# Will this change to a Trainium2 kernel pass its check?

The kernel runs 3 model parts in a row (vith, stable3, phimoe) on the 8 cores of one Trainium2 chip. It is written with Tile and Bass and kept as a source tree under src/, which a build step joins into one file. The check builds it, runs it in the instruction-level simulator with the race detector on, and compares the outputs with a reference. The source before the change passes.

## The change

~~~diff
--- a/src/vith/load.py
+++ b/src/vith/load.py
@@ -45,7 +45,7 @@
     for i in range(2):
         load(k, f"w_o{i}", k.t.w_o[:, i * 5 : i * 5 + 5], w[:, i * 5 : i * 5 + 5])
 def third(k):
-    k.sp.wait_ge(k.s.t_mix, 2 * SENT)
-    load(k, "w_up", k.t.w_up[:], k.ins["vith_w_up"].rearrange("(p j) n -> p j n", p=128))
-    load(k, "w_down", k.t.w_down[:], k.ins["vith_w_down"].rearrange("(p j) n -> p j n", p=128))
+    for n, sem, sent in (("w_up", k.s.t_mix, 2), ("w_down", k.s.t_h2, 1)):
+        k.sp.wait_ge(sem, sent * SENT)
+        load(k, n, getattr(k.t, n)[:], k.ins[f"vith_{n}"].rearrange("(p j) n -> p j n", p=128))
 
--- a/src/vith/mlp.py
+++ b/src/vith/mlp.py
@@ -3,12 +3,12 @@
 from src.common.stream import N
 from src.common.types import FN
 from src.vith.config import HID, KT
-from src.vith.norm2 import first_group
+from src.vith.norm2 import BY_ACT, first_group
 def hidden(k, g):
     return (k.t.hid0, k.t.hid1)[g % 2]
 def part(k, m):
     return ((k.t.part0[:], k.s.t_p0), (k.t.part1[:], k.s.t_p1), (k.t.part2[:], k.s.t_p2))[m % 3]
-def up(k, g, u, f, a, d, i=None):
+def up(k, g, u, f, a, i=None, held=None):
     s, T, pe = k.s, k.t, k.pe
     cols = slice(0, 256) if g else slice(i * 128, i * 128 + 128)
     ps = k.pa[a % 2][:, 0, cols]
@@ -18,8 +18,8 @@
         pe.wait_ge(s.ld[N["w_up"] % 16], 16 * (N["w_up"] // 16 + 1))
     pe.wait_ge(s.a_free, max(a - 1, 0))
     for j in range(KT):
-        if g == f == 0 and j in (0, 4):
-            pe.wait_ge(*((s.d_free, d) if j else (s.a_free, a)))
+        if g == f == 0 and j in (0, BY_ACT[i]):
+            pe.wait_ge((s.a_free, s.d_free)[j > 0], held[j > 0])
         tokens = T.all2[:, u, :, j].rearrange("p r i q -> p i r q") if g else first_group(k)[:, j, cols]
         op = pe.matmul(ps, T.w_up[:, j, f::HID], tokens, start=j == 0, stop=j == KT - 1)
     op.then_inc(s.a_full, 1)
--- a/src/vith/norm2.py
+++ b/src/vith/norm2.py
@@ -6,6 +6,7 @@
 from src.common.types import FN, OP
 from src.vith.config import GROUPS
 ROWS = slice(0, 96)
+BY_ACT = (4, 2)
 def part(k, n, cols, after_d):
     k.dve.wait_ge(k.s.d_free, after_d)
     return norm.part(k, n, k.t.x1[:], ROWS, 1280, range(cols.start // 320, cols.stop // 320))
@@ -55,10 +56,10 @@
     pe.wait_ge((s.r_h20, s.r_h20b)[i], GAIN)
     out = first_group(k)[:, :, i * 128 : i * 128 + 128]
     for js, eng, free, full, n, slot in (
-        (range(4), k.act, s.a_free, s.a_full, a, k.pa[a % 2]),
-        (range(4, 10), k.dve, s.d_free, s.d_full, d, k.pd[d % 2]),
+        (range(BY_ACT[i]), k.act, s.a_free, s.a_full, a, k.pa[a % 2]),
+        (range(BY_ACT[i], 10), k.dve, s.d_free, s.d_full, d, k.pd[d % 2]),
     ):
-        place = [slot[:, x // 4, x % 4 * 128 : x % 4 * 128 + 128] for x in range(6)]
+        place = [slot[:, x // 4, x % 4 * 128 : x % 4 * 128 + 128] for x in range(8)]
         pe.wait_ge(free, max(n - 1, 0))
         for ps, j in zip(place, js):
             op = pe.matmul(ps, T.h2r[:, i, j::10], T.eye[:], start=True, stop=True)
--- a/src/vith/order.py
+++ b/src/vith/order.py
@@ -152,21 +152,24 @@
     finish.give_credit(k, g, d)
     return d
 def mlp_groups(k, a, d, y0):
-    held = []
-    for i in range(2):
-        if i:
-            a, d = norm2.first_columns(k, 1, a, d)
+    blocks, held = (a, d), []
+    for i in range(2):
         for f in range(HID):
-            a = mlp.up(k, 0, GROUPS[0], f, a, d, i)
-            if (i, f) in ((0, 2), (1, 1), (1, 3)):
-                weights.combine(k, 4 + i + f // 3)
+            a = mlp.up(k, 0, GROUPS[0], f, a, i, blocks)
+            if i == 0 and f == 2:
+                a, d = second = norm2.first_columns(k, 1, a, d)
+            if i and f in (1, 3):
+                weights.combine(k, 4 + f // 2)
+        blocks = second
         held.append(a)
     phimoe_load.middle(k, a)
     for i in range(2):
         a, d = mlp.down(k, 0, i, a, d, held[i])
         mlp.send(k, 0, i, a, d)
+        if i == 0:
+            weights.combine(k, 6)
     for f in range(HID):
-        a = mlp.up(k, 1, GROUPS[1], f, a, d)
+        a = mlp.up(k, 1, GROUPS[1], f, a)
         if f % 2 == 0:
             weights.combine(k, 7 + f // 2)
     held = a
@@ -177,7 +180,7 @@
             finish.norm_group(k, 7, 0, d)
         sends.append((i, a, d))
     for f in range(HID):
-        a = mlp.up(k, 2, GROUPS[2], f, a, d)
+        a = mlp.up(k, 2, GROUPS[2], f, a)
         if f == 0:
             d = finish.flip_group(k, 7, 0, d)
             for i, *held in sends:
~~~

## Review

The change moves the second block's transposes, shifts the split between the two engines and alters the load of w_down. What does the rest of src/vith/mlp.py do with held, hid and the counters a and d?

~~~text
$ cat -n src/vith/mlp.py | sed -n '1,80p'
1	from src.common.consts import col
2	from src.common.exchange import GAIN, SENT, scatter_tile
3	from src.common.stream import N
4	from src.common.types import FN
5	from src.vith.config import HID, KT
6	from src.vith.norm2 import first_group
7	def hidden(k, g):
8	    return (k.t.hid0, k.t.hid1)[g % 2]
9	def part(k, m):
10	    return ((k.t.part0[:], k.s.t_p0), (k.t.part1[:], k.s.t_p1), (k.t.part2[:], k.s.t_p2))[m % 3]
11	def up(k, g, u, f, a, d, i=None):
12	    s, T, pe = k.s, k.t, k.pe
13	    cols = slice(0, 256) if g else slice(i * 128, i * 128 + 128)
14	    ps = k.pa[a % 2][:, 0, cols]
15	    if f == 0:
16	        if g:
17	            pe.wait_ge((s.r_h21, s.r_h22)[g - 1], GAIN)
18	        pe.wait_ge(s.ld[N["w_up"] % 16], 16 * (N["w_up"] // 16 + 1))
19	    pe.wait_ge(s.a_free, max(a - 1, 0))
20	    for j in range(KT):
21	        if g == f == 0 and j in (0, 4):
22	            pe.wait_ge(*((s.d_free, d) if j else (s.a_free, a)))
23	        tokens = T.all2[:, u, :, j].rearrange("p r i q -> p i r q") if g else first_group(k)[:, j, cols]
24	        op = pe.matmul(ps, T.w_up[:, j, f::HID], tokens, start=j == 0, stop=j == KT - 1)
25	    op.then_inc(s.a_full, 1)
26	    k.act.wait_ge(s.a_full, a + 1)
27	    k.act.activation(hidden(k, g)[:, f, cols], ps, FN.Gelu_apprx_tanh, bias=col(k, "b_up", f)).then_inc(s.a_free, 1)
28	    return a + 1
29	def down(k, g, i, a, d, after_a, between=None):
30	    s, T, pe = k.s, k.t, k.pe
31	    m = 2 * g + i
32	    room, sent = part(k, m)
33	    pe.wait_ge(s.ld[N["w_down"] % 16], 16 * (N["w_down"] // 16 + 1))
34	    for c in range(2):
35	        if c and between:
36	            d = between(d)
37	        eng, free, full, n, ring = ((k.act, s.a_free, s.a_full, a, k.pa), (k.dve, s.d_free, s.d_full, d, k.pd))[c]
38	        ps = ring[n % 2]
39	        pe.wait_ge(free, max(n - 1, 0))
40	        for h in range(2):
41	            lo = c * 640 + h * 320
42	            for f in range(HID):
43	                if c == h == 0:
44	                    pe.wait_ge(s.a_free, after_a - HID + 1 + f)
45	                op = pe.matmul(ps[:, h, :320], hidden(k, g)[:, f, i * 128 : i * 128 + 128], T.w_down[:, f, lo : lo + 320], start=f == 0, stop=f == HID - 1)
46	        op.then_inc(full, 1)
47	        eng.wait_ge(full, n + 1)
48	        if m >= 3:
49	            eng.wait_ge(sent, SENT * (m // 3))
50	        out = room[:, c * 640 : c * 640 + 640].rearrange("p (h n) -> p h n", h=2)
51	        (eng.copy if eng is k.act else eng.tensor_copy)(out, ps[:, :, :320]).then_inc(free, 1)
52	    return a + 1, d + 1
53	def send(k, g, i, after_a, after_d):
54	    s = k.s
55	    room, sent = part(k, 2 * g + i)
56	    if g == 2 and i == 0:
57	        k.pool.wait_ge(s.cr0, GAIN)
58	    k.pool.wait_ge(s.a_free, after_a)
59	    k.pool.wait_ge(s.d_free, after_d)
60	    scatter_tile(k, k.t.inbox[:, 1 - g % 2, i], room, (s.r_in0, s.r_in1)[g % 2], sent)
~~~

What do first_columns, columns, first_group and send in src/vith/norm2.py write, wait for and increment?

~~~text
$ cat -n src/vith/norm2.py | sed -n '1,80p'
1	from src.common import norm
2	from src.common.consts import col
3	from src.common.exchange import GAIN, push
4	from src.common.flip import blocks, flip
5	from src.common.stream import N
6	from src.common.types import FN, OP
7	from src.vith.config import GROUPS
8	ROWS = slice(0, 96)
9	def part(k, n, cols, after_d):
10	    k.dve.wait_ge(k.s.d_free, after_d)
11	    return norm.part(k, n, k.t.x1[:], ROWS, 1280, range(cols.start // 320, cols.stop // 320))
12	def rows(k, n, last):
13	    norm.root(k, n, ROWS, last)
14	    norm.center(k, n, k.t.x1[:], ROWS, k.t.h2[:])
15	def add_bias(k, n):
16	    s, T, pool = k.s, k.t, k.pool
17	    pool.wait_ge(s.ld[N["b_down"] % 16], 16 * (N["b_down"] // 16 + 1))
18	    pool.wait_ge(s.n_xn, n + 1)
19	    pool.tensor_tensor(T.x1[:], T.x1[:], T.b_down[:], OP.add).then_inc(s.xo, 1)
20	def columns(k, n, a, d):
21	    s, T, pe = k.s, k.t, k.pe
22	    pe.wait_ge(s.n_xn, n + 1)
23	    halves = blocks(k.pa[a % 2], 4, 96), blocks(k.pd[d % 2], 6, 96)
24	    pe.wait_ge(s.a_free, max(a - 1, 0))
25	    flip(k, halves[0], T.h2[:], ROWS, range(4), 10).then_inc(s.a_full, 1)
26	    pe.wait_ge(s.d_free, max(d - 1, 0))
27	    flip(k, halves[1], T.h2[:], ROWS, range(4, 10), 10).then_inc(s.d_full, 1)
28	    k.act.wait_ge(s.colf, 2)
29	    k.act.wait_ge(s.a_full, a + 1)
30	    k.dve.wait_ge(s.d_full, d + 1)
31	    for j in range(10):
32	        ps = (halves[0][:, j] if j < 4 else halves[1][:, j - 4]).rearrange("p (u i q) -> p u i q", u=3, i=2)
33	        if j < 4:
34	            op = k.act.activation(T.h2T[:, :, j], ps, FN.Identity, scale=col(k, "g_m", j), bias=col(k, "b_m", j))
35	        else:
36	            op = k.dve.tensor_scalar(T.h2T[:, :, j], ps, col(k, "g_m", j), col(k, "b_m", j), OP.mult, OP.add)
37	        if j in (3, 9):
38	            op.then_inc((s.a_free, s.d_free)[j == 9], 1)
39	    return a + 1, d + 1
40	def send_first(k, n):
41	    s, lo = k.s, 32 * GROUPS[0]
42	    k.pool.wait_ge(s.n_xn, n + 1)
43	    for i, recv in enumerate((s.r_h20, s.r_h20b)):
44	        push(k, k.t.h2r[:, i], k.t.h2[lo + 16 * i : lo + 16 * i + 16, :], recv, s.t_h2, repeat="R p n -> S (R p) n")
45	def send(k, after_a, after_d):
46	    s, T = k.s, k.t
47	    k.pool.wait_ge(s.a_free, after_a)
48	    k.pool.wait_ge(s.d_free, after_d)
49	    for u, recv in zip(GROUPS[1:], (s.r_h21, s.r_h22)):
50	        push(k, T.all2[:, u], T.h2T[:, u], recv, s.t_h2, repeat="R p j i q -> S p R j i q")
51	def first_group(k):
52	    return k.t.all2[:, GROUPS[0]].rearrange("p r j i q -> p (r j i q)").rearrange("p (j n) -> p j n", j=10)
53	def first_columns(k, i, a, d):
54	    s, T, pe = k.s, k.t, k.pe
55	    pe.wait_ge((s.r_h20, s.r_h20b)[i], GAIN)
56	    out = first_group(k)[:, :, i * 128 : i * 128 + 128]
57	    for js, eng, free, full, n, slot in (
58	        (range(4), k.act, s.a_free, s.a_full, a, k.pa[a % 2]),
59	        (range(4, 10), k.dve, s.d_free, s.d_full, d, k.pd[d % 2]),
60	    ):
61	        place = [slot[:, x // 4, x % 4 * 128 : x % 4 * 128 + 128] for x in range(6)]
62	        pe.wait_ge(free, max(n - 1, 0))
63	        for ps, j in zip(place, js):
64	            op = pe.matmul(ps, T.h2r[:, i, j::10], T.eye[:], start=True, stop=True)
65	        op.then_inc(full, 1)
66	        eng.wait_ge(full, n + 1)
67	        for ps, j in zip(place, js):
68	            if eng is k.act:
69	                op = eng.activation(out[:, j], ps, FN.Identity, scale=col(k, "g_m", j), bias=col(k, "b_m", j))
70	            else:
71	                op = eng.tensor_scalar(out[:, j], ps, col(k, "g_m", j), col(k, "b_m", j), OP.mult, OP.add)
72	        op.then_inc(free, 1)
73	    return a + 1, d + 1
~~~

The printed lines showed that send_first and send in norm2.py (lines 40 to 50) push four times against t_h2, and that down waits on a_free from after_a - HID + 1. The hazards are the w_down wait on t_h2 meeting several increments, renumbered a/d counts, and eight blocks in a pd slot. Where does src/ use t_h2 and SENT?

~~~text
$ grep -rnE 't_h2|\bSENT\b|t_mix' src
src/stable3/order.py:2:from src.common.exchange import SENT
src/stable3/order.py:60:        k.act.wait_ge(k.s.t_p0, 2 * SENT)
src/stable3/out_proj.py:1:from src.common.exchange import GAIN, SENT, scatter_tile
src/stable3/out_proj.py:32:        eng.wait_ge(sent, 2 * SENT)
src/schedule.py:1:from src.common.exchange import GAIN, PAIR_GAIN, SENT
src/schedule.py:10:    vith_sends = (s.t_mix, 2), (s.t_h2, 4), (s.t_n, 2), (s.t_p0, 2), (s.t_p1, 2), (s.t_p2, 2)
src/schedule.py:13:        pool.wait_ge(sem, SENT * n)
src/schedule.py:42:    done |= {(s.r_in2, 4 * GAIN): [y1[0][:, :]], (s.t_m, SENT): [y1[1][:, :]]}
src/common/exchange.py:4:SENT = 16
src/common/sems.py:18:    "t_mix", "t_h2", "t_n", "t_h", "t_y", "t_cr",
src/vith/norm2.py:44:        push(k, k.t.h2r[:, i], k.t.h2[lo + 16 * i : lo + 16 * i + 16, :], recv, s.t_h2, repeat="R p n -> S (R p) n")
src/vith/norm2.py:50:        push(k, T.all2[:, u], T.h2T[:, u], recv, s.t_h2, repeat="R p j i q -> S p R j i q")
src/vith/mlp.py:2:from src.common.exchange import GAIN, SENT, scatter_tile
src/vith/mlp.py:49:            eng.wait_ge(sent, SENT * (m // 3))
src/vith/out_proj.py:16:    push(k, k.t.got[48 * u : 48 * u + 48], k.t.mix[:, 3 * u : 3 * u + 3], k.s.r_mix, k.s.t_mix, rearrange="R (S p) t c -> S (t p) R c")
src/vith/load.py:3:from src.common.exchange import SENT
src/vith/load.py:48:    k.sp.wait_ge(k.s.t_mix, 2 * SENT)
src/phimoe/norm.py:2:from src.common.exchange import SENT, push
src/phimoe/norm.py:11:        k.dve.wait_ge(sem, 2 * SENT)
src/phimoe/load.py:2:from src.common.exchange import GAIN, SENT
src/phimoe/load.py:41:        k.sp.wait_ge(sem, 2 * SENT)
~~~

The list showed t_h2 filled by the two pushes of send_first and the two of send, and waited on at schedule.py lines 10 to 13 for four sends. The changed load would wait for one SENT of 16. How does push in src/common/exchange.py issue its transfer, and on which queue?

~~~text
$ cat -n src/common/exchange.py | sed -n '1,60p'
1	from src.common.types import ALL
2	GAIN = 16
3	PAIR_GAIN = 32
4	SENT = 16
5	def hello(k):
6	    k.pool.remote_sem_update_broadcast(k.s.hello, k.s.t_cr, bir_kernel_barrier=ALL)
7	def push(k, dst, src, recv, sent, **pattern):
8	    k.pool.remote_dma_broadcast_einops(dst, src, recv, sent, **pattern)
9	def scatter_tile(k, inbox, part, recv, sent):
10	    push(k, inbox, part, recv, sent, rearrange="R (S p) n -> S (R p) n")
11	def credit(k, sem):
12	    k.pool.remote_sem_update_broadcast(sem, k.s.t_cr)
~~~

Lines 7 to 8 of exchange.py showed push as one pool call, remote_dma_broadcast_einops, and line 4 sets SENT to 16; these lines did not show how the increments are made. Where do the libraries name the race on a semaphore?

~~~text
$ grep -rnE '[Ss]emaphore.{0,40}[Rr]ace|race.{0,40}semaphore|more than one increment|different increments|unordered (increment|update)' lib/concourse
(library or docs, not printed)
~~~

The results pointed to the class SemaphoreRace at race_detector.pyi line 42, but did not state the rule for concurrent increments. Which pages under docs/ describe the race detector and how waits on a shared semaphore are judged?

~~~text
$ grep -rnE 'race detector|RaceCondition|local_sem|wait_ge.{0,80}(two|both|several|other)|same semaphore' docs
(library or docs, not printed)
~~~

The docs lines gave a PSUM rule per bank and quadrant (02-psum.md line 206) but no rule for two transfers incrementing one local count. Does any other place in src/ define BY_ACT or call up with the old arguments?

~~~text
$ grep -rnE 'BY_ACT|mlp\.up\(|first_columns\(|mlp_groups|load\.third|\bthird\(|pa = |pd = |HID =|KT =' src
src/stable3/config.py:1:HEADS, KT = 4, 10
src/schedule.py:31:        a, d = vith.mlp_groups(k, a, d, y0[1])
src/common/arena.py:26:    k.pa, k.pd = ([nc.alloc_psum_tensor(f"{r}{i}", [128, 2, 512], mybir.dt.float32) for i in range(2)] for r in ("pa", "pd"))
src/vith/config.py:2:HID = 5
src/vith/norm2.py:53:def first_columns(k, i, a, d):
src/vith/order.py:23:    load.third(k)
src/vith/order.py:145:    a, d = norm2.first_columns(k, 0, a, d)
src/vith/order.py:154:def mlp_groups(k, a, d, y0):
src/vith/order.py:158:            a, d = norm2.first_columns(k, 1, a, d)
src/vith/order.py:160:            a = mlp.up(k, 0, GROUPS[0], f, a, d, i)
src/vith/order.py:169:        a = mlp.up(k, 1, GROUPS[1], f, a, d)
src/vith/order.py:180:        a = mlp.up(k, 2, GROUPS[2], f, a, d)
src/vith/load.py:47:def third(k):
src/phimoe/further.py:7:    T, pa, pd = k.t, k.pa, k.pd
~~~

arena.py line 26 showed pa and pd as two [128, 2, 512] F32 tensors each, so eight blocks of 128 fit one slot, and config.py line 2 gives HID 5. That leaves w_down's wait for one of four sends. What do the docs on DMA engines say of the count of a semaphore that several transfers raise, and of their order of completion?

~~~text
$ grep -rnE '(complete|completion|finish).{0,60}(order|first)|one semaphore|shared semaphore|several DMAs|wait_ge\(.{0,20}(16|32)' docs/trainium-docs/engines/05-dma-engines.md
(library or docs, not printed)
~~~

Line 152 of docs/trainium-docs/engines/05-dma-engines.md says that a count below the total can be met by a mix of two transfers in flight on one semaphore. What does the text around it say about the simulator's response?

~~~text
$ cat -n docs/trainium-docs/engines/05-dma-engines.md | sed -n '138,160p'
(library or docs, not printed)
~~~

Line 152 of 05-dma-engines.md answered for hardware: two transfers in flight may fill a lower count; the simulator's response was not stated. Does DVE have an order behind the columns g_m and b_m that it now reads for blocks 2 and 3, and is there a source precedent for one SENT among several sends?

~~~text
$ grep -rnE 'colf|\bt_m\b|t_q1|t_y0' src
src/stable3/weights.py:7:        act.wait_ge(s.colf, 3)
src/stable3/weights.py:24:    pe.wait_ge(s.colf, 3)
src/stable3/out_proj.py:18:    ps, sent = ps[n % 2], (s.t_q0, s.t_q1)[i % 2]
src/stable3/out_proj.py:45:    scatter_tile(k, T.inbox3[:, i % 2, cols], T.part3[:, i % 2, cols], (s.r_in2, s.r_in3)[h], (s.t_q0, s.t_q1)[i % 2])
src/schedule.py:11:    other_sends = (s.t_q0, 4), (s.t_q1, 4), (s.t_h, 1), (s.t_m, 1), (s.t_y, 9), (s.t_cr, 3), (s.hello, 1)
src/schedule.py:42:    done |= {(s.r_in2, 4 * GAIN): [y1[0][:, :]], (s.t_m, SENT): [y1[1][:, :]]}
src/common/sections.py:3:        "eye low lowT one_row sel cols colf eps st mv rcp upper one_all zero b_qkv row_qkv bcol_a hT xn w_raw w_qkv xs qk v "
src/common/sections.py:13:        "eye low lowT sel colf eps st mv rcp y0 row3 rows4 w3 hn w_o3 pick w_gate0 w_gate1 w_gate1b w_upm cs sn P3a0 P3a1 "
src/common/consts.py:11:    "colf": (1408, (128, 117), F32, 0, 8),
src/common/consts.py:51:    return k.t.colf[rows, COLS[name][0] + j : COLS[name][0] + j + 1]
src/common/sems.py:6:    "colf", "wsc", "wsv",
src/common/sems.py:19:    "t_p0", "t_p1", "t_p2", "t_q0", "t_q1", "t_m",
src/vith/norm2.py:28:    k.act.wait_ge(s.colf, 2)
src/vith/prep.py:9:    k.dve.tensor_copy(k.t.colf[:, lo:hi], k.t.cols[:, lo:hi]).then_inc(k.s.colf, 1)
src/vith/prep.py:13:    eng.wait_ge(k.s.colf, 1)
src/vith/prep.py:31:    pe.wait_ge(s.colf, 1)
src/phimoe/finish.py:10:    push(k, k.t.inbox4[:], k.t.yx[:], k.s.r_m, k.s.t_m, rearrange="R p (S n) -> S p R n", sizes={"S": 8})
src/phimoe/load.py:40:    for sem in (k.s.t_p1, k.s.t_p2, k.s.t_q1):
~~~

Where does third stand in src/vith/order.py relative to the pushes, and does anything else on SP or pool order the w_down wait against the later sends?

~~~text
$ cat -n src/vith/order.py | sed -n '1,60p'
1	from src.common import arena, consts, exchange, warm
2	from src.common.stream import N
3	from src.common.types import FN
4	from src.phimoe import load as phimoe_load
5	from src.phimoe import route
6	from src.stable3 import load as stable3_load
7	from src.stable3 import qkv as qkv3
8	from src.stable3 import weights
9	from src.vith import attend, embed, finish, load, mlp, norm2, out_proj, prep, qkv
10	from src.vith.config import GROUPS, HID, TILES
11	def idle(k, a, count):
12	    slot, free = arena.deep(k, a + 1)
13	    k.pe.wait_ge(k.s.a_free, free)
14	    for _ in range(count):
15	        k.pe.matmul(slot[:, 0, :], k.t.eye[:], k.t.xs[:, 0, :512], start=True, stop=True)
16	def front(k):
17	    load.first(k)
18	    load.second(k)
19	    stable3_load.small(k)
20	    phimoe_load.early(k)
21	    load.output(k)
22	    stable3_load.early(k)
23	    load.third(k)
24	    consts.make(k)
25	    warm.start(k, 80)
26	    warm.table(k, FN.Exp)
27	    consts.make_sel(k)
28	    embed.stats(k, 0)
29	    prep.bias_columns(k)
30	    prep.to_float(k, 0, 20, N["b_a"], 1)
31	    embed.center(k, 0, 0)
32	    embed.stats(k, 1)
33	    prep.scale_weights(k, k.dve, "qk", range(8), k.s.wsc)
34	    exchange.hello(k)
35	    embed.center(k, 1, 0)
36	    for t in range(2, 4):
37	        embed.stats(k, t)
38	    a = d = 0
39	    flipped, rows = [], []
40	    def flip(a):
41	        flipped.append(embed.flip_tile(k, len(flipped), a))
42	        return flipped[-1]
43	    def project(a):
44	        rows.append(qkv.project(k, "qk", len(rows), a, max(bias, flipped[len(rows)])))
45	        return rows[-1]
46	    def columns(t, a):
47	        return qkv.columns(k, t, a, rows[t])
48	    a = flip(a)
49	    prep.scale_weights(k, k.act, "qk", range(8, 10), k.s.wsc)
50	    a = bias = prep.bias_row(k, "qk", a)
51	    idle(k, a, 3)
52	    qkv.project(k, "qk", 0, a + 1, bias, js=range(5))
53	    a = flip(a)
54	    a = qkv.project(k, "qk", 0, a, bias, js=range(5, 10))
55	    rows.append(a)
56	    embed.center(k, 2, flipped[0])
57	    embed.stats(k, 4)
58	    embed.center(k, 3, flipped[1])
59	    a = project(a)
60	    a = columns(0, a)
~~~

Those lines showed that DVE itself writes colf (prep.py line 9), that t_m has one push, finish.py line 10, and that third is traced in front at order.py line 23; lines 1 to 60 showed no order between the w_down wait and the later sends. Does the check report the wait on t_h2 for 16?

## Verdict

1. The change delays w_down until t_h2 reaches SENT, moves first_columns(1) into block 0's ups, splits its blocks 2 and 8, and shifts combine 4 to 6.
2. PSUM: arena.py line 26 gives [128, 2, 512] F32 slots, so eight blocks fit; norm2.py line 62 and mlp.py line 19 keep the a - 1 and d - 1 waits.
3. Block 1's reads: held is second, so j = 0 waits on a_free and j = 2 on d_free, matching BY_ACT. One DVE copy (prep.py line 9) writes all of colf's g_m and b_m columns, and DVE already reads them for blocks 4 to 9 in the passing source; blocks 2 and 3 add no new write to be ordered behind.
4. down's wait after_a - HID + 1 + f: the inserted count makes f = 0 to 2 wait one higher, never too low.
5. Heaviest risk: t_h2 takes four pushes of 16 (norm2.py lines 44 and 50; total 64 in schedule.py lines 10 to 13). send_first issues two back to back with no wait between them. SP's wait for 16 can therefore be met by increments of either push, or a mix (05-dma-engines.md line 152). The old wait was t_mix at 2 * SENT, likely its full total by schedule.py line 10. Nothing read orders the second push after SP's wait. The simulator's exact rule was not read, but SemaphoreRace exists; this likely fires.

Forecast: semaphore race.

## The check

~~~text
tile_stack_vith_stable3_phimoe.py: 45 modules, 1807 lines
E   concourse.bass_interp.WorkerRaceCondition: Worker process crashed during simulation: 1 (exit code 1), 2 (exit code 1), 3 (exit code 1), 4 (exit code 1), 5 (exit code 1), 6 (exit code 1), 7 (exit code 1), 8 (exit code 1)
E   Worker 1 raised bass_rust.SemaphoreRace: SP (I-279) waits for semaphore $147 t_h2 >= 16, which can be met by Pool (I-1366) (incremented it to 16) and also by Pool (I-1367) (incremented it to 32): on hardware the wait may pass after either.
E   (The other workers' errors are in this exception's `raised`, and on stderr.)
1 failed
~~~

## Finding the cause

The output named SP's wait t_h2 >= 16, met by Pool I-1366 to 16 and by I-1367 to 32, so the verdict's step 5 fired. A receive count of the first block may mark the same moment. Where is r_h20 raised, waited for and cleared in src/?

~~~text
$ grep -rnE 'r_h2|sem_clear|clear\(' src
src/common/sems.py:14:    "r_mix", "r_h20", "r_h20b", "r_h21", "r_h22",
src/vith/norm2.py:44:    for i, recv in enumerate((s.r_h20, s.r_h20b)):
src/vith/norm2.py:50:    for u, recv in zip(GROUPS[1:], (s.r_h21, s.r_h22)):
src/vith/norm2.py:56:    pe.wait_ge((s.r_h20, s.r_h20b)[i], GAIN)
src/vith/mlp.py:17:            pe.wait_ge((s.r_h21, s.r_h22)[g - 1], GAIN)
src/phimoe/experts.py:74:def clear(k):
src/phimoe/order.py:5:    experts.clear(k)
src/phimoe/load.py:22:            k.sp.wait_ge(k.s.r_h22, GAIN)
~~~

How does src/schedule.py wait for the sends and finish the semaphores, and does it hold any rule on who may wait for a receive count?

~~~text
$ cat -n src/schedule.py | sed -n '1,50p'
1	from src.common.exchange import GAIN, PAIR_GAIN, SENT
2	from src.common.sections import finished, marked
3	from src.common.types import BF
4	from src.phimoe import further
5	from src.phimoe import order as phimoe
6	from src.stable3 import order as stable3
7	from src.vith import order as vith
8	def settle(k):
9	    s, pool = k.s, k.pool
10	    vith_sends = (s.t_mix, 2), (s.t_h2, 4), (s.t_n, 2), (s.t_p0, 2), (s.t_p1, 2), (s.t_p2, 2)
11	    other_sends = (s.t_q0, 4), (s.t_q1, 4), (s.t_h, 1), (s.t_m, 1), (s.t_y, 9), (s.t_cr, 3), (s.hello, 1)
12	    for sem, n in vith_sends + other_sends:
13	        pool.wait_ge(sem, SENT * n)
14	def store(k, out, src):
15	    k.nc.sync.dma_start(out=out, in_=src, cond=k.pid == 0)
16	def store_rows(k, out, rows, c):
17	    store(k, *(x.rearrange("(a b c) n -> b a (c n)", b=16, c=c) for x in (out, rows[:, :])))
18	def store_group(k, y0, u):
19	    store_rows(k, k.outs[0][256 * u : 256 * u + 256, :], y0[u], 4)
20	    k.tc.no_sync_barrier()
21	def run(k):
22	    tc, nc, s, outs = k.tc, k.nc, k.s, k.outs
23	    y0 = [nc.dram_tensor(f"y0_{u}", [256, 1280], BF, addr_space="Shared") for u in range(3)]
24	    y1 = [nc.dram_tensor(f"y1_{g}", [256, 2560], BF, addr_space="Shared") for g in range(2)]
25	    y2 = [nc.dram_tensor(f"y2_{i}", [128, 2048], BF, addr_space="Shared") for i in range(2)]
26	    done = {(s.r_y01, PAIR_GAIN): [y0[1][:, :]]}
27	    with tc.tile_critical(name="vith", done=done):
28	        a, d = vith.front(k)
29	        a, d = vith.attention(k, a, d)
30	        a, d = vith.owner(k, a, d)
31	        a, d = vith.mlp_groups(k, a, d, y0[1])
32	        done |= marked(k, "vith", s.mark_v)
33	    store_group(k, y0, 1)
34	    done = {(s.r_y00, PAIR_GAIN): [y0[0][:, :]], (s.r_y02, PAIR_GAIN): [y0[2][:, :]]}
35	    with tc.tile_critical(name="first", done=done):
36	        a, d = stable3.first(k, a, d, y0)
37	        done |= marked(k, "first", s.mark_f)
38	    for u in (2, 0):
39	        store_group(k, y0, u)
40	    done = {(s.r_y10, PAIR_GAIN): [y1[0][:, :]], (s.r_y11, PAIR_GAIN): [y1[1][:, :]]}
41	    done |= {(s.r_y20, PAIR_GAIN): [y2[0][:, :]], (s.r_y21, PAIR_GAIN): [y2[1][:, :]]}
42	    done |= {(s.r_in2, 4 * GAIN): [y1[0][:, :]], (s.t_m, SENT): [y1[1][:, :]]}
43	    with tc.tile_critical(name="second", done=done):
44	        a, d = stable3.second(k, a, d, y1[0])
45	        a, d = phimoe.first_pass(k, a, d, y1[1])
46	        a, d = phimoe.output(k, a, d, y2)
47	        settle(k)
48	        done |= finished(k, "second", a, d)
49	    for g in range(2):
50	        store_rows(k, outs[1][256 * g : 256 * g + 256, :], y1[g], 2)
~~~

The list showed r_h20 raised by the single push at i = 0 (norm2.py line 44), waited for at GAIN by PE (line 56), with no clear of it in src/; schedule.py lines 8 to 13 hold no rule on such waits. Does the check pass when SP waits for r_h20 instead of the first SENT of t_h2?

The message names SP's wait t_h2 >= 16, met by Pool I-1366 (to 16) and by Pool I-1367 (to 32). send_first (src/vith/norm2.py lines 43 to 44) issues two pushes on Pool back to back, both adding SENT to t_h2, and send (lines 49 to 50) adds two more; schedule.py line 10 counts four. Nothing makes a later push wait until SP has passed at 16, so that count can be filled by parts of different pushes. The old third waited for t_mix at 2 * SENT ahead of both loads. The change's entry ("w_down", k.s.t_h2, 1) in third of src/vith/load.py set it off. The receive count r_h20 is named by the push at i = 0 alone; it counts arrivals, not the core's own sends as t_h2 does.

~~~diff
--- a/src/vith/load.py
+++ b/src/vith/load.py
@@ -1,6 +1,6 @@
 import concourse.bass as bass
 from src.common.consts import COLS
-from src.common.exchange import SENT
+from src.common.exchange import GAIN, SENT
 from src.common.stream import load
 def column(k, name, src, **how):
     lo, n = COLS[name]
@@ -45,7 +45,7 @@
     for i in range(2):
         load(k, f"w_o{i}", k.t.w_o[:, i * 5 : i * 5 + 5], w[:, i * 5 : i * 5 + 5])
 def third(k):
-    for n, sem, sent in (("w_up", k.s.t_mix, 2), ("w_down", k.s.t_h2, 1)):
-        k.sp.wait_ge(sem, sent * SENT)
+    for n, sem, count in (("w_up", k.s.t_mix, 2 * SENT), ("w_down", k.s.r_h20, GAIN)):
+        k.sp.wait_ge(sem, count)
         load(k, n, getattr(k.t, n)[:], k.ins[f"vith_{n}"].rearrange("(p j) n -> p j n", p=128))
 
~~~

The kernel likely passes: r_h20 reaches GAIN only through the first block's push, PE already waits for that count, and w_down still loads behind the first exchange. A second fault that the first error hid remains possible but is less likely.

~~~text
tile_stack_vith_stable3_phimoe.py: 45 modules, 1807 lines
Relative error of output 0 in the simulator: 3.505e-03
Relative error of output 1 in the simulator: 5.006e-03
Relative error of output 2 in the simulator: 6.035e-03
1 passed
~~~

The fix was run again with one part left out at a time (lines of the changed kernel):
- src/vith/load.py:3: needed; without it: E   NameError: name 'GAIN' is not defined
- src/vith/load.py:48: needed; without it: E   concourse.bass_interp.WorkerRaceCondition: Worker process crashed during simulation: 1 (exit code 1), 2 (exit code 1), 3 (exit code 1), 4 (exit code 1), 5 (exit code 1), 6 (exit code 1), 7 (exit c

## Why

In src/vith/load.py the changed third makes SP wait for t_h2 >= 16 before it loads w_down. In src/vith/norm2.py send_first issues two pushes on Pool with no wait between them, both on t_h2, and send adds two more. The check raised SemaphoreRace: Pool I-1366, which brought t_h2 to 16, can meet the wait, and so can Pool I-1367, which brought it to 32. With SP waiting for r_h20 at GAIN instead, and the rest of the change kept, the check passed; with line 48 of load.py left out of that fix, a WorkerRaceCondition came back, its detail cut off in the print.

In these runs a wait for one SENT of t_h2 failed where two pushes on t_h2 followed each other with no wait between them; waits for t_mix at 2 * SENT and for r_h20 at GAIN held.

Read before the verdict: src/vith/mlp.py:1-80, src/vith/norm2.py:1-80, src/common/exchange.py:1-60, docs/trainium-docs/engines/05-dma-engines.md:138-160, src/vith/order.py:1-60.
